# Will this change to a Trainium2 kernel pass its check?

The kernel runs 3 model parts in a row (vith, stable3, phimoe) on the 8 cores of one Trainium2 chip. It is written with Tile and Bass and kept as a source tree under src/, which a build step joins into one file. The check builds it, runs it in the instruction-level simulator with the race detector on, and compares the outputs with a reference. The source before the change passes.

## The change

~~~diff
--- a/src/schedule.py
+++ b/src/schedule.py
@@ -48,7 +48,8 @@
     for g in c.GROUPS:
         ln2.open_exchanges(env, g)
         ln2.clear(env, g)
-    attn.run(env, fold.Bias(env, (attend.MIX, *attend.WEIGHTS)).steps())
+    bias = fold.Bias(env, (attend.MIX, 0, 1)).steps()
+    attn.run(env, bias[0:5])
     for g in c.GROUPS:
         oproj.begin(env, g)
     for n in range(3):
@@ -61,7 +62,9 @@
     oproj.piece(env, c.R, 1)
     oproj.piece(env, c.R, 2)
     h2 = ln2.normalize(env, c.R)
-    warm.pe(env, 20, 0)
+    for step in bias[5:]:
+        step()
+    warm.pe(env, 10, 2)
     up.run(env, c.Z, [lambda: ln2.turned(env, c.R, h2), lambda: ln2.keep(env, c.R)], fold.weight_steps(env),
            lambda last: env.stream.start(moe_load.up(env, 0), after=last))
     lm_hand.open_exchanges(env)
--- a/src/stable3/plan.py
+++ b/src/stable3/plan.py
@@ -4,7 +4,7 @@
 BUFFERS = (
     Buf("stable3.w_lo", (P, 3, c.KT, c.WIDTH), BF16, "start", "stable3.first"),
     Buf("stable3.w_hi", (P, 3, c.KT, c.WIDTH), BF16, "start", "vith.down.z"),
-    Buf("stable3.b_cols", (P, 2 * c.KT, 32), BF16, "start", "vith.qkv"),
+    Buf("stable3.b_cols", (P, 2 * c.KT, 32), BF16, "start", "vith.up.z"),
     Buf("stable3.bias", (P, 3 * c.WIDTH), BF16, "start", "stable3.first"),
     Buf("stable3.w_o", (P, 3, c.DIM), BF16, "start", "phimoe.hand"),
     Buf("stable3.trig", (P, 2, c.TILES, c.ROPE), BF16, "start", "stable3.first"),
~~~

## Review

The diff moves part of the fold.Bias steps from attn.run to after ln2.normalize in src/schedule.py and lengthens stable3.b_cols in src/stable3/plan.py to the stage vith.up.z. What stands around both hunks of src/schedule.py, in which order do the stages run, and what else lies between the old and the new place of the bias steps?

~~~text
$ cat -n src/schedule.py | sed -n '1,80p'
1	import concourse.bass as bass
2	from concourse import mybir
3	from src.common import attend, consts, warm
4	from src.common.arena import Arena
5	from src.common.consts import Consts
6	from src.common.rank0 import Rank0
7	from src.common.stream import Stream
8	from src.phimoe import config as mc, hand as moe_hand, layer as moe, load as moe_load, plan as moe_plan, route
9	from src.stable3 import fold, hand as lm_hand, layer, load as lm_load, oproj as lm_oproj, plan as lm_plan, reduce as lm_reduce
10	from src.vith import attn, config as c, down, front, ln2, load, oproj, plan, reduce, up
11	PE, ACT, DVE, POOL = (getattr(mybir.EngineType, name) for name in ("PE", "Activation", "DVE", "Pool"))
12	SBUF_BYTES = 205 * 1024
13	def run(env, stack):
14	    tc, nc = env.tc, env.nc
15	    bufs = consts.BUFFERS + warm.BUFFERS + plan.BUFFERS + lm_plan.BUFFERS + moe_plan.BUFFERS
16	    sbuf = stack.enter_context(tc.tile_pool(name="arena", bufs=1))
17	    psum = stack.enter_context(tc.tile_pool(name="banks", bufs=1, space=bass.MemoryType.PSUM))
18	    env.small = stack.enter_context(tc.tile_pool(name="small", bufs=4))
19	    env.arena = Arena(sbuf, psum, bufs, SBUF_BYTES)
20	    print("arena peak", env.arena.peak)
21	    env.stream, env.rank0, env.moves = Stream(env), Rank0(env), {}
22	    env.x1, env.x1_parts, env.h2T_all, env.hidT, env.got, env.y0, env.got_mix, env.got3, env.w_in = {}, {}, {}, {}, {}, {}, {}, {}, {}
23	    with tc.manual_schedule(engines={PE, ACT, DVE, POOL}):
24	        begin(env)
25	        vith(env)
26	        stable3(env)
27	        phimoe(env)
28	def begin(env):
29	    env.consts = k = Consts(env)
30	    warm.begin(env)
31	    env.stream.start([k.columns_load(0)] + load.first(env) + [k.columns_load(1)] + lm_load.qkv(env) + load.rest(env) + lm_load.rest(env)
32	                     + moe_load.gates(env))
33	    load.own_rows(env)
34	    env.qkT = env.place("vith.qkT")
35	    attend.pad(env, env.qkT, 2)
36	    k.make_columns(0)
37	    warm.pe(env, 22, 7)
38	    front.begin(env)
39	def constants(env):
40	    env.consts.rest()
41	    env.consts.make_columns(1)
42	    fold.columns(env)
43	    for g in c.GROUPS:
44	        attn.open_exchange(env, g)
45	    route.constants(env)
46	def vith(env):
47	    front.run(env, constants)
48	    for g in c.GROUPS:
49	        ln2.open_exchanges(env, g)
50	        ln2.clear(env, g)
51	    attn.run(env, fold.Bias(env, (attend.MIX, *attend.WEIGHTS)).steps())
52	    for g in c.GROUPS:
53	        oproj.begin(env, g)
54	    for n in range(3):
55	        oproj.piece(env, c.Z, n)
56	    h2 = ln2.normalize(env, c.Z)
57	    oproj.piece(env, c.R, 0)
58	    ln2.turned(env, c.Z, h2)
59	    down.open_exchanges(env, c.Z)
60	    ln2.keep(env, c.Z)
61	    oproj.piece(env, c.R, 1)
62	    oproj.piece(env, c.R, 2)
63	    h2 = ln2.normalize(env, c.R)
64	    warm.pe(env, 20, 0)
65	    up.run(env, c.Z, [lambda: ln2.turned(env, c.R, h2), lambda: ln2.keep(env, c.R)], fold.weight_steps(env),
66	           lambda last: env.stream.start(moe_load.up(env, 0), after=last))
67	    lm_hand.open_exchanges(env)
68	    down.open_exchanges(env, c.R)
69	    layer.begin(env)
70	    sums = reduce.Reduce(env, c.Z, (0, 1, 2))
71	    down.run(env, c.Z, [lambda m=m: sums.begin(m) for m in range(3)])
72	    up.run(env, c.R)
73	    moe.prepare(env)
74	    for m in range(3):
75	        sums.finish(m)
76	    warm.pe(env, 8, 3)
77	    lm_hand.run(env, env.y0[c.Z][0:c.Z.own, :], (6, 7))
78	    down.run(env, c.R)
79	    warm.pe(env, 8, 6)
80	def stable3(env):
~~~

src/schedule.py lines 51 to 66 showed the order: attn.run with the bias steps, oproj pieces, ln2.normalize for R, warm.pe, then up.run for Z with fold.weight_steps; the new loop stands before warm.pe. In src/stable3/fold.py, how many steps does Bias make, which banks does the tuple choose, and which tiles does each step read and write?

~~~text
$ cat -n src/stable3/fold.py | sed -n '1,75p'
1	from concourse import mybir
2	from src.common import mm
3	from src.common.env import F32
4	from src.stable3 import config as c
5	OP = mybir.AluOpType
6	ACT = mybir.ActivationFunctionType
7	STRIP = 32
8	def columns(env):
9	    b = env.b_cols = env.place("stable3.b_cols")
10	    env.nc.gpsimd.memset(b[:], 0.0)
11	    at = env.consts.first_column("stable3_b_a")
12	    env.nc.gpsimd.tensor_copy(b[:, :, 0], env.consts.columns[:, at:at + 2 * c.KT])
13	class Bias:
14	    def __init__(self, env, banks):
15	        self.env, self.banks = env, banks
16	        self.rows = env.bias3 = env.place("stable3.bias")
17	    def steps(self):
18	        return [lambda n=n, m=m: self._step(n, m) for n in range(3) for m in range(5)]
19	    def _step(self, n, m):
20	        env = self.env
21	        if m == 0:
22	            self.ps = env.bank(self.banks[n], [128, c.WIDTH], F32, "bias3")
23	        for x in range(4):
24	            k = 5 * x + m
25	            w = (env.w_lo, env.w_hi)[k // c.KT][:, n, k % c.KT, :]
26	            env.nc.tensor.matmul(self.ps[x * STRIP:(x + 1) * STRIP, :], env.b_cols[:, k, :], w, start=m == 0, stop=m == 4)
27	        if m == 4:
28	            mm.copy(env, "act", self.rows[:, n * c.WIDTH:(n + 1) * c.WIDTH], self.ps[:])
29	def weight_steps(env):
30	    return [lambda k=k: _weight(env, k) for k in range(c.KT)]
31	def _weight(env, k):
32	    lo, hi, gain = env.w_lo[:, :, k, :], env.w_hi[:, :, k, :], env.consts.column
33	    env.nc.scalar.activation(lo, lo, ACT.Copy, scale=gain("stable3_g_a", k))
34	    env.nc.vector.scalar_tensor_tensor(lo, hi, gain("stable3_g_a", c.KT + k), lo, op0=OP.mult, op1=OP.add)
~~~

src/stable3/fold.py lines 18 to 28 showed fifteen steps, five for each n, one bank for each n, reads of b_cols, w_lo and w_hi and an Act copy into stable3.bias; lines 29 to 34 overwrite w_lo afterwards. The hazards are b_cols sharing bytes to vith.up.z, banks 0 and 1, fewer fillers in attn.run, and the w_lo order. What does the plan in the diff's third hunk place, and until which stages?

~~~text
$ cat -n src/stable3/plan.py | sed -n '1,60p'
1	from src.common.arena import Buf
2	from src.common.env import BF16, F32, P
3	from src.stable3 import config as c
4	BUFFERS = (
5	    Buf("stable3.w_lo", (P, 3, c.KT, c.WIDTH), BF16, "start", "stable3.first"),
6	    Buf("stable3.w_hi", (P, 3, c.KT, c.WIDTH), BF16, "start", "vith.down.z"),
7	    Buf("stable3.b_cols", (P, 2 * c.KT, 32), BF16, "start", "vith.qkv"),
8	    Buf("stable3.bias", (P, 3 * c.WIDTH), BF16, "start", "stable3.first"),
9	    Buf("stable3.w_o", (P, 3, c.DIM), BF16, "start", "phimoe.hand"),
10	    Buf("stable3.trig", (P, 2, c.TILES, c.ROPE), BF16, "start", "stable3.first"),
11	    Buf("stable3.zn", (c.OWN, c.HALF), BF16, "stable3.hand", "stable3.hand"),
12	    Buf("stable3.zT", (P, c.KT // 2, c.OWN), BF16, "stable3.hand", "stable3.hand", 2),
13	    Buf("stable3.zT_all", (P, 8, c.KT // 2, c.OWN), BF16, "vith.up.z", "stable3.qkv", 2),
14	    Buf("stable3.hT", (P, c.KT, P), BF16, "stable3.hand", "stable3.first", c.TILES),
15	    Buf("stable3.qk", (P, 2 * c.HEADS, c.HD), BF16, "stable3.qkv", "stable3.first", 4),
16	    Buf("stable3.turned", (P, 4, 2 * c.HEADS, c.ROPE), BF16, "stable3.qkv", "stable3.first", 2),
17	    Buf("stable3.v", (P, c.TILES, c.HEADS, c.HD + 1), BF16, "vith.down.z", "stable3.attn"),
18	    Buf("stable3.qkT", (P, 2 * c.HEADS, c.TOKENS), BF16, "vith.down.z", "stable3.attn"),
19	    Buf("stable3.pT", (P, c.HEADS, c.PT[-1]), BF16, "stable3.first", "stable3.attn"),
20	    Buf("stable3.mix", (P, c.WIDTH), BF16, "stable3.first", "stable3.attn", 2),
21	    Buf("stable3.mixT", (P, 3, c.TOKENS), BF16, "vith.down.z", "phimoe.hand"),
22	    Buf("stable3.part.0", (P, 2, c.DIM // 2), BF16, "stable3.first", "phimoe.hand", 2),
23	    Buf("stable3.got.0", (P, 2, c.DIM // 2), BF16, "vith.up.r", "phimoe.hand", 2),
24	    Buf("stable3.part.1", (P, 2, c.DIM // 2), BF16, "stable3.attn", "stable3.reduce", 2),
25	    Buf("stable3.got.1", (P, 2, c.DIM // 2), BF16, "stable3.first", "stable3.reduce", 2),
26	    Buf("stable3.y1.0", (P, c.DIM), BF16, "stable3.first", "phimoe.reduce"),
27	    Buf("stable3.y1.1", (P, c.DIM), BF16, "stable3.reduce", "phimoe.reduce"),
28	)
~~~

The step code in src/stable3/fold.py takes each bank through env.bank with a number from the tuple, and the new tuple names banks 0 and 1 for n of 1 and 2. Which lines of src/ take or define banks, which files use bank numbers 0 and 1, and where are MIX and WEIGHTS of attend set?

~~~text
$ grep -rnE '\.bank\(|def bank|MIX\b|WEIGHTS\b|BANKS?\b' src
src/stable3/reduce.py:14:            ps = env.bank(banks[(3 * side + n) % len(banks)], [32, width], name="y1")
src/stable3/config.py:7:MIX = ((0, 128), (128, 128), (256, 64))
src/stable3/hand.py:16:        zT, pt = env.place("stable3.zT", x), env.bank(banks[x], [128, N, c.OWN], BF16, "zT")
src/stable3/attn.py:17:        ps = env.bank(attend.SCORES[n], [128, PAIR, 512], name="s_tr3")
src/stable3/attn.py:24:        ps = self.env.bank(bank, [128, PAIR, 256], name="max_row3")
src/stable3/attn.py:35:        ps = env.bank(attend.WEIGHTS[j % 2], [128, PAIR, 256], name="s_rt3")
src/stable3/attn.py:50:        ps = env.bank(bank, [128, c.HEADS, c.HD + 1], name="mix3")
src/stable3/attn.py:57:        pt = env.bank(bank, [128, 3, 128], BF16, "mixT3")
src/stable3/attn.py:58:        for n, (at, width) in enumerate(c.MIX):
src/stable3/fold.py:22:            self.ps = env.bank(self.banks[n], [128, c.WIDTH], F32, "bias3")
src/stable3/qkv.py:12:            ps[n] = env.bank(self.banks[n], [128, c.WIDTH], name="qkv3")
src/stable3/qkv.py:24:        pt = env.bank(bank, [c.HD, 2 * c.HEADS, 128], BF16, "qkT3")
src/stable3/oproj.py:15:            ps = env.bank(banks[(2 * n + i) % len(banks)], [128, width], name="o3")
src/schedule.py:51:    attn.run(env, fold.Bias(env, (attend.MIX, *attend.WEIGHTS)).steps())
src/common/warm.py:8:    ps = env.bank(bank, [P, 512], name="warm")
src/common/arena.py:5:BANK = 2048
src/common/arena.py:60:    def bank(self, first, shape, dtype, name="ps"):
src/common/arena.py:63:        return self.psum.tile(list(shape), dtype, name=label, tag=label, offset=first * BANK)
src/common/env.py:22:    def bank(self, first, shape, dtype=F32, name="ps"):
src/common/env.py:23:        return self.arena.bank(first, shape, dtype, name)
src/common/attend.py:8:SCORES, WEIGHTS, ROWS, MIX = (0, 2), (4, 5), 6, 7
src/vith/down.py:4:BANKS = (4, 5, 7)
src/vith/down.py:13:            ps = env.bank(BANKS[(g.tiles * m + n) % 3], [128, width], name="down")
src/vith/reduce.py:11:        ps, cols = env.bank(self.banks[m], [g.own, width], name="y0"), slice(at, at + width)
src/vith/ln2.py:24:        ps = [env.bank(bank, [128, n, g.own], BF16, "h2T") for bank in (6 if g is c.Z else 2, 7)]
src/vith/front.py:22:        ps = [env.bank(TURN[first // 4 + odd], [128, len(ks) // 2, 256], BF16, "hT") for odd in range(2)]
src/vith/front.py:30:    nc, ps = env.nc, env.bank(QKV[i % 2], [128, c.QKV], name="qkv")
src/vith/front.py:40:    pt = env.bank(HEADS[i % 2], [c.HD, 4, 128], BF16, "qkT")
src/vith/attn.py:20:        ps = env.bank(attend.SCORES[n % 2], [128, 2, 512], name="s_tr")
src/vith/attn.py:26:        ps = env.bank(attend.ROWS, [128, len(self.heads), g.tokens], name="max_row")
src/vith/attn.py:34:        ps = env.bank(attend.WEIGHTS[j % 2], [128, n, self.g.tokens], name="s_rt")
src/vith/attn.py:44:        ps = env.bank((attend.MIX, attend.SCORES[0])[n % 2], [128, c.HEADS, c.HD + 1], name="mix")
src/vith/attn.py:51:        pA, pB = (env.bank(attend.SCORES[1] + x, [128, 128], BF16, "mixT") for x in range(2))
src/vith/up.py:5:BANKS = {c.Z: (6, 0, 1, 3, 4), c.R: (6, 3, 6, 3, 6)}
src/vith/up.py:14:            self.ps[f] = env.bank(BANKS[g][f], [128, 8, g.own], name="up")
src/vith/oproj.py:3:    env.x1[g] = [env.bank((0 if g is c.Z else 3) + n, [g.own, width], name="x1") for n, (_, width) in enumerate(c.cuts())]
src/phimoe/expert.py:8:        ps = env.bank(banks[first // 4 % len(banks)], [128, 4, 2 * c.CHUNK], name="hT3")
src/phimoe/expert.py:19:    ps = env.bank(bank, [128, c.FT, c.CHUNK], name="up3")
src/phimoe/expert.py:30:    ps = env.bank(bank, [2 * c.CHUNK, 512], name="down3")
src/phimoe/expert.py:37:    ps = env.bank(bank, [128, 512], name="back3")
(43 lines in all)
~~~

The grep gave banks 0 to 2 to x1 of Z in src/vith/oproj.py, banks 6, 0, 1, 3, 4 to up of Z, and its bank maker is src/common/arena.py line 60; src/stable3/plan.py line 7 ended b_cols at vith.qkv. How does src/common/arena.py place buffers over stages?

~~~text
$ cat -n src/common/arena.py | sed -n '1,70p'
1	import random
2	from dataclasses import dataclass
3	from concourse import mybir
4	from src.common import clock
5	BANK = 2048
6	GRAIN = 64
7	@dataclass(frozen=True)
8	class Buf:
9	    name: str
10	    shape: tuple
11	    dtype: object
12	    first: str
13	    last: str
14	    copies: int = 1
15	    @property
16	    def bytes(self):
17	        n = mybir.dt.size(self.dtype)
18	        for d in self.shape[1:]:
19	            n *= d
20	        return -(-n // GRAIN) * GRAIN
21	    @property
22	    def life(self):
23	        return clock.at(self.first), clock.at(self.last)
24	def _fit(bufs):
25	    placed, offsets = [], {}
26	    for b in bufs:
27	        size, (lo, hi) = b.bytes * b.copies, b.life
28	        assert lo <= hi, f"{b.name}: lives backwards"
29	        at = 0
30	        for o, n in sorted((o, n) for o, n, (s, e) in placed if s <= hi and lo <= e):
31	            if at + size <= o:
32	                break
33	            at = max(at, o + n)
34	        placed.append((at, size, (lo, hi)))
35	        offsets[b.name] = at
36	    return offsets, max(o + n for o, n, _ in placed)
37	def solve(bufs, limit):
38	    rng = random.Random(1)
39	    by_size = sorted(bufs, key=lambda b: (-b.bytes * b.copies, b.name))
40	    best = _fit(by_size)
41	    for _ in range(400):
42	        if best[1] <= limit:
43	            break
44	        best = min(best, _fit(sorted(by_size, key=lambda b: -b.bytes * b.copies * rng.uniform(0.5, 2))), key=lambda f: f[1])
45	    assert best[1] <= limit, f"the buffers need {best[1]} bytes of {limit}"
46	    return best
47	class Arena:
48	    def __init__(self, sbuf, psum, bufs, limit):
49	        self.sbuf, self.psum = sbuf, psum
50	        self.bufs = {b.name: b for b in bufs}
51	        assert len(self.bufs) == len(bufs), "two buffers of one name"
52	        self.offsets, self.peak = solve(bufs, limit)
53	        self.count = 0
54	    def place(self, name, copy=0):
55	        b = self.bufs[name]
56	        assert 0 <= copy < b.copies
57	        self.count += 1
58	        label = f"{name.replace('.', '_')}_{self.count}"
59	        return self.sbuf.tile(list(b.shape), b.dtype, name=label, tag=label, offset=self.offsets[name] + copy * b.bytes)
60	    def bank(self, first, shape, dtype, name="ps"):
61	        self.count += 1
62	        label = f"{name}_{self.count}"
63	        return self.psum.tile(list(shape), dtype, name=label, tag=label, offset=first * BANK)
~~~

src/common/arena.py lines 24 to 36 showed that buffers whose stage intervals do not meet may share bytes. Line 4 names clock and line 23 its function at. Which stages exist in src/common/clock.py, and where do vith.qkv and vith.up.z stand among them?

~~~text
$ grep -rnE . src/common/clock.py
1:STAGES = (
2:    "start",
3:    "vith.qkv", "vith.attn.z", "vith.attn.r",
4:    "vith.oproj.z", "vith.ln2.z", "vith.oproj.r", "vith.ln2.r",
5:    "vith.up.z", "vith.down.z", "vith.up.r", "vith.reduce.z", "stable3.hand", "vith.down.r",
6:    "stable3.qkv", "stable3.first", "stable3.attn", "phimoe.hand",
7:    "phimoe.up", "stable3.reduce", "phimoe.down", "phimoe.reduce",
8:    "end",
9:)
10:def at(stage):
11:    return STAGES.index(stage)
~~~

src/common/arena.py line 30 lets buffers with disjoint stage intervals share bytes, and line 45 refuses a peak above the limit. Which buffers does src/ declare, with what stages and sizes, so that the neighbours of b_cols can be weighed?

~~~text
$ grep -rnE '\bBuf\("(vith|phimoe|consts|common|warm|const|k)|^    Buf\("[^s]|Buf\(f"|^(DIM|KT|FT|WIDTH|HEADS|HD|QKV|TOKENS|TILES|OWN|HALF|CHUNK|PT|ROPE|Z|R|GROUPS|FF|LOCAL|HID)\b.*=|arena peak|^[A-Z_, ]+ = ' src
src/main.py:5:ALL = ("core_a", "core_b", "hbm")
src/stable3/config.py:1:TOKENS, DIM, HALF = 512, 2560, 1280
src/stable3/config.py:2:TILES, KT = 4, HALF // 128
src/stable3/config.py:3:HEADS, HD, ROPE = 4, 80, 10
src/stable3/config.py:4:WIDTH = HEADS * HD
src/stable3/config.py:5:EPS, SCALE = 1e-6, 0.111803399
src/stable3/config.py:6:OWN = 64
src/stable3/config.py:7:MIX = ((0, 128), (128, 128), (256, 64))
src/stable3/config.py:8:PT = (0, 512, 896, 1152, 1280)
src/stable3/hand.py:6:N = c.KT // 2
src/stable3/layer.py:5:ACT = mybir.ActivationFunctionType
src/stable3/layer.py:6:OUT = (4, 5, 6, 7)
src/stable3/attn.py:4:PAIR = 2
src/stable3/plan.py:4:BUFFERS = (
src/stable3/fold.py:5:OP = mybir.AluOpType
src/stable3/fold.py:6:ACT = mybir.ActivationFunctionType
src/stable3/fold.py:7:STRIP = 32
src/stable3/oproj.py:4:CUTS = ((0, 512), (512, 512), (1024, 256))
src/schedule.py:11:PE, ACT, DVE, POOL = (getattr(mybir.EngineType, name) for name in ("PE", "Activation", "DVE", "Pool"))
src/schedule.py:12:SBUF_BYTES = 205 * 1024
src/schedule.py:20:    print("arena peak", env.arena.peak)
src/common/mm.py:3:ACT = mybir.ActivationFunctionType
src/common/clock.py:1:STAGES = (
src/common/norm.py:3:OP = mybir.AluOpType
src/common/norm.py:4:ACT = mybir.ActivationFunctionType
src/common/rank0.py:5:POOL, SP = mybir.EngineType.Pool, mybir.EngineType.SP
src/common/rank0.py:6:ARMS = 128
src/common/warm.py:3:BUFFERS = (Buf("warm", (P, 512), BF16, "start", "end"),)
src/common/arena.py:5:BANK = 2048
src/common/arena.py:6:GRAIN = 64
src/common/consts.py:5:OP = mybir.AluOpType
src/common/consts.py:6:MASKED = -1.0e30
src/common/consts.py:7:COLUMNS = (
src/common/consts.py:11:WIDTH = sum(n for _, n in COLUMNS)
src/common/consts.py:12:SEL, EARLY = 48, 2
src/common/consts.py:13:BUFFERS = (
src/common/consts.py:14:    Buf("ident", (P, P), BF16, "start", "end"),
src/common/consts.py:15:    Buf("neg_ident", (P, P), BF16, "start", "stable3.attn"),
src/common/consts.py:16:    Buf("ones", (1, P), BF16, "start", "end"),
src/common/consts.py:17:    Buf("neg_half", (P, 1), F32, "start", "end"),
(124 lines in all)
~~~

src/common/clock.py lines 2 to 9 put vith.up.z after vith.ln2.r, so the new end stage covers the loop's place by name; the grep for buffers stopped at forty lines, before the vith buffers. Which buffers does src/vith declare, with what bytes and stages?

~~~text
$ grep -rnE 'Buf\(|^[A-Z_]+(, [A-Z_]+)* = |Group\(|wait_early|steps|fillers' src/vith
src/vith/down.py:4:BANKS = (4, 5, 7)
src/vith/config.py:2:TOKENS, DIM = 768, 1280
src/vith/config.py:3:TILES, KT = TOKENS // 128, DIM // 128
src/vith/config.py:4:HEADS, HD = 2, 80
src/vith/config.py:5:QKV = 3 * HEADS * HD
src/vith/config.py:6:FF, FT = 640, 5
src/vith/config.py:7:EPS, SCALE = 1e-6, 0.111803399
src/vith/config.py:24:Z, R = Group("z", 2, 4), Group("r", 0, 2)
src/vith/config.py:25:GROUPS = (Z, R)
src/vith/front.py:4:TURN, QKV, HEADS = (0, 1, 2, 7), (3, 4), (5, 6)
src/vith/attn.py:6:ACT = mybir.ActivationFunctionType
src/vith/attn.py:63:def run(env, fillers):
src/vith/attn.py:66:    attend.weave(z0.fronts(), fillers)
src/vith/plan.py:4:ONCE = (
src/vith/plan.py:5:    Buf("vith.x", (P, c.DIM), BF16, "start", "vith.qkv", 6),
src/vith/plan.py:6:    Buf("vith.xn", (P, c.DIM), BF16, "vith.qkv", "vith.qkv", 4),
src/vith/plan.py:7:    Buf("vith.hT", (P, c.KT, c.TOKENS), BF16, "vith.qkv", "vith.qkv"),
src/vith/plan.py:8:    Buf("vith.w_qkv", (P, 3, c.KT, 160), BF16, "start", "vith.qkv"),
src/vith/plan.py:9:    Buf("vith.b_qkv", (1, c.QKV), BF16, "start", "vith.qkv"),
src/vith/plan.py:10:    Buf("vith.qk", (P, 320), BF16, "vith.qkv", "vith.qkv", 3),
src/vith/plan.py:11:    Buf("vith.v", (P, c.TILES, c.HEADS, c.HD + 1), BF16, "vith.qkv", "vith.attn.r"),
src/vith/plan.py:12:    Buf("vith.qkT", (P, 4, c.TOKENS), BF16, "start", "vith.attn.r"),
src/vith/plan.py:13:    Buf("vith.mix", (P, 160), BF16, "vith.attn.z", "vith.attn.r", 3),
src/vith/plan.py:14:    Buf("vith.w_oA", (P, 8, c.DIM), BF16, "start", "vith.oproj.r"),
src/vith/plan.py:15:    Buf("vith.w_oB", (P, 2, c.DIM), BF16, "start", "vith.oproj.r"),
src/vith/plan.py:16:    Buf("vith.b_o", (1, c.DIM), BF16, "start", "vith.oproj.r"),
src/vith/plan.py:17:    Buf("vith.b_down", (64, c.DIM), BF16, "start", "vith.up.z"),
src/vith/plan.py:18:    Buf("vith.w_up", (P, c.KT, c.FF), BF16, "start", "vith.up.r"),
src/vith/plan.py:19:    Buf("vith.w_down", (P, c.FT, c.DIM), BF16, "start", "vith.down.r"),
src/vith/plan.py:27:        Buf(g.buf("pT"), (P, c.HEADS, c.TILES, g.tokens), BF16, "vith.attn.z", at("attn")),
src/vith/plan.py:28:        Buf(g.buf("mixA"), (P, 8, g.own), BF16, at("attn"), at("oproj")),
src/vith/plan.py:29:        Buf(g.buf("mixB"), (32, 8, g.own), BF16, at("attn"), at("oproj")),
src/vith/plan.py:30:        Buf(g.buf("gotA"), (P, 8, g.own), BF16, "start", at("oproj")),
src/vith/plan.py:31:        Buf(g.buf("gotB"), (P, 2, g.own), BF16, "start", at("oproj")),
src/vith/plan.py:32:        Buf(g.buf("x_own"), (g.own, c.DIM), BF16, "start", at("oproj")),
src/vith/plan.py:33:        Buf(g.buf("x1_hi"), (P, c.DIM), BF16, "vith.attn.z", at("reduce")),
src/vith/plan.py:34:        Buf(g.buf("x1_lo"), (P, c.DIM), BF16, "vith.attn.z", at("reduce")),
src/vith/plan.py:35:        Buf(g.buf("h2"), (g.own, c.DIM), BF16, at("ln2"), turned),
src/vith/plan.py:36:        Buf(g.buf("h2T"), (P, c.KT // 2, g.own), BF16, at("ln2"), turned, 2),
src/vith/plan.py:37:        Buf(g.buf("h2T_all"), (P, 8, c.KT // 2, g.own), BF16, "vith.attn.z", at("up"), 2),
(52 lines in all)
~~~

src/vith/plan.py lines 33 to 37 start x1_hi, x1_lo and h2T_all at vith.attn.z, inside the new interval of b_cols, so those cannot share its bytes; later buffers stay open. The bank hazard remains: src/vith/oproj.py line 3 gives x1 of Z banks 0 to 2. Where does src/vith/ln2.py read x1, before or after keep for Z, and what does turned do with bank 2?

~~~text
$ cat -n src/vith/ln2.py | sed -n '1,60p'
1	from src.common import mm, norm, turn
2	from src.common.env import BF16
3	from src.common.exchange import Exchange
4	from src.vith import config as c
5	def normalize(env, g):
6	    mean, rstd = norm.stats_of(env, [[x[:] for x in env.x1[g]]], c.EPS)
7	    h2 = env.place(g.buf("h2"))
8	    shift = norm.shift_of(env, mean, rstd)
9	    for n, (at, width) in enumerate(c.cuts()):
10	        out, x = h2[:, at:at + width], env.x1[g][n][:]
11	        if n == 0:
12	            norm.apply(env, "act", out, x, rstd, shift)
13	        else:
14	            norm.normalize(env, out, x, mean, rstd)
15	    return h2
16	def open_exchanges(env, g):
17	    env.h2T_all[g] = [env.place(g.buf("h2T_all"), x) for x in range(2)]
18	    for x in range(2):
19	        env.moves[g, "h2T", x] = Exchange(env, env.h2T_all[g][x])
20	def turned(env, g, h2):
21	    n = c.KT // 2
22	    for x in range(2):
23	        h2T = env.place(g.buf("h2T"), x)
24	        ps = [env.bank(bank, [128, n, g.own], BF16, "h2T") for bank in (6 if g is c.Z else 2, 7)]
25	        for k in range(n):
26	            turn.block(env, ps[k % 2][:, k, :], turn.features(h2, c.KT, n * x + k))
27	        for k in range(n):
28	            norm.gain_bias(env, "act" if k % 2 else "dve", h2T[:, k, :], ps[k % 2][:, k, :],
29	                           env.consts.column("vith_g_m", n * x + k), env.consts.column("vith_b_m", n * x + k))
30	        env.moves[g, "h2T", x].gather(h2T, "R p k j -> S p R k j")
31	def keep(env, g):
32	    hi, lo = env.x1_parts[g]
33	    for n, (at, width) in enumerate(c.cuts()):
34	        cols = (slice(0, g.own), slice(at, at + width))
35	        mm.copy(env, "act", hi[cols], env.x1[g][n][:])
36	        env.nc.vector.tensor_sub(lo[cols], env.x1[g][n][:], hi[cols])
37	    own = slice(0, g.own)
38	    env.nc.vector.tensor_add(lo[own, :], lo[own, :], env.b_down[own, :])
39	def clear(env, g):
40	    env.x1_parts[g] = env.place(g.buf("x1_hi")), env.place(g.buf("x1_lo"))
41	    for part in env.x1_parts[g]:
42	        for row in (32, 64):
43	            if row >= g.own:
44	                env.nc.gpsimd.memset(part[row:row * 2, :], 0.0)
~~~

src/vith/ln2.py lines 33 to 38 show keep copying x1 out by Act and vector, and src/schedule.py line 60 puts it for Z ahead of the new loop, so banks 0 to 2 are read first; line 24 gives turned for R banks 2 and 7. Which vith buffers, declared after line 19 of src/vith/plan.py, start after vith.up.z and could take the bytes of b_cols before the loop?

~~~text
$ cat -n src/vith/plan.py | sed -n '20,60p'
20	)
21	def _group(g):
22	    def at(stage):
23	        return "stable3.qkv" if (stage, g) == ("reduce", c.R) else f"vith.{stage}.{g.name}"
24	    last = "stable3.reduce" if g is c.Z else "phimoe.hand"
25	    turned = at("ln2") if g is c.Z else "vith.up.z"
26	    return (
27	        Buf(g.buf("pT"), (P, c.HEADS, c.TILES, g.tokens), BF16, "vith.attn.z", at("attn")),
28	        Buf(g.buf("mixA"), (P, 8, g.own), BF16, at("attn"), at("oproj")),
29	        Buf(g.buf("mixB"), (32, 8, g.own), BF16, at("attn"), at("oproj")),
30	        Buf(g.buf("gotA"), (P, 8, g.own), BF16, "start", at("oproj")),
31	        Buf(g.buf("gotB"), (P, 2, g.own), BF16, "start", at("oproj")),
32	        Buf(g.buf("x_own"), (g.own, c.DIM), BF16, "start", at("oproj")),
33	        Buf(g.buf("x1_hi"), (P, c.DIM), BF16, "vith.attn.z", at("reduce")),
34	        Buf(g.buf("x1_lo"), (P, c.DIM), BF16, "vith.attn.z", at("reduce")),
35	        Buf(g.buf("h2"), (g.own, c.DIM), BF16, at("ln2"), turned),
36	        Buf(g.buf("h2T"), (P, c.KT // 2, g.own), BF16, at("ln2"), turned, 2),
37	        Buf(g.buf("h2T_all"), (P, 8, c.KT // 2, g.own), BF16, "vith.attn.z", at("up"), 2),
38	        Buf(g.buf("hidT"), (P, c.FT, g.tokens), BF16, at("up"), at("down")),
39	        Buf(g.buf("part"), (P, g.tiles, 512), BF16, at("down"), at("reduce"), 3),
40	        Buf(g.buf("got"), (P, g.tiles, 512), BF16, "vith.ln2.z", at("reduce"), 3),
41	        Buf(g.buf("y0"), (P, c.DIM), BF16, "vith.ln2.r", last),
42	    )
43	BUFFERS = ONCE + _group(c.Z) + _group(c.R)
~~~

src/vith/plan.py lines 38 to 41 showed got and y0 starting at vith.ln2.z and vith.ln2.r, inside the new interval of b_cols, so they are kept apart from it. The memory sum stays open: phimoe weights are loaded around up.run per src/schedule.py line 66. Which phimoe buffers live at vith.attn.z to vith.up.z, and how large are they?

~~~text
$ grep -rnE 'Buf\(|^[A-Z]+(, [A-Z]+)* = [0-9A-Z]' src/phimoe
src/phimoe/config.py:1:TOKENS, DIM, KT = 256, 2048, 16
src/phimoe/config.py:2:EXPERTS, FF = 2, 448
src/phimoe/config.py:3:CHUNK, CHUNKS = 64, TOKENS // 64
src/phimoe/config.py:4:EPS = 1e-6
src/phimoe/config.py:5:OWN = 32
src/phimoe/config.py:6:FT = 7
src/phimoe/config.py:7:HALVES = 2
src/phimoe/config.py:8:HALF = DIM // HALVES
src/phimoe/plan.py:7:    Buf("phimoe.w_in.0", (P, c.KT, 2 * c.FF), BF16, "vith.up.z", "phimoe.up"),
src/phimoe/plan.py:8:    Buf("phimoe.w_in.1", (P, c.KT, 2 * c.FF), BF16, "stable3.first", "phimoe.up"),
src/phimoe/plan.py:9:    Buf("phimoe.w_down", (P, 4, c.DIM // 4), BF16, "phimoe.hand", "phimoe.down", 4 * c.EXPERTS),
src/phimoe/plan.py:10:    Buf("phimoe.gates", (P, 2, c.EXPERTS), BF16, "start", "phimoe.down"),
src/phimoe/plan.py:11:    Buf("phimoe.route", (P, 6, 2, c.EXPERTS), F32, "vith.up.z", "phimoe.down"),
src/phimoe/plan.py:12:    Buf("phimoe.upper", (P, P), BF16, "start", "vith.down.z"),
src/phimoe/plan.py:13:    Buf("phimoe.all_ones", (P, P), BF16, "start", "vith.down.z"),
src/phimoe/plan.py:14:    Buf("phimoe.iota", (P, c.CHUNK), F32, "start", "phimoe.down"),
src/phimoe/plan.py:15:    Buf("phimoe.sel", (P, 2, SLOTS), BF16, "vith.up.z", "phimoe.down", 2),
src/phimoe/plan.py:16:    Buf("phimoe.spread", (P, 2, SLOTS), BF16, "vith.up.z", "phimoe.down"),
src/phimoe/plan.py:17:    Buf("phimoe.back", (SLOTS, 2, P), BF16, "vith.up.z", "phimoe.down", 2),
src/phimoe/plan.py:18:    Buf("phimoe.flag", (1, 1), mybir.dt.int32, "vith.up.z", "phimoe.down"),
src/phimoe/plan.py:19:    Buf("phimoe.hn", (c.OWN, c.DIM), BF16, "phimoe.hand", "phimoe.hand"),
src/phimoe/plan.py:20:    Buf("phimoe.h_all", (P, 2, c.DIM), BF16, "stable3.first", "phimoe.down"),
src/phimoe/plan.py:21:    Buf("phimoe.hT", (P, c.KT, SLOTS), BF16, "phimoe.up", "phimoe.down"),
src/phimoe/plan.py:22:    Buf("phimoe.silu", (P, 4, c.CHUNK), F32, "phimoe.up", "phimoe.down", c.EXPERTS),
src/phimoe/plan.py:23:    Buf("phimoe.hid", (P, 4, c.CHUNK), BF16, "phimoe.up", "phimoe.down", 2 * c.EXPERTS),
src/phimoe/plan.py:24:    Buf("phimoe.y", (SLOTS, c.DIM), BF16, "phimoe.up", "phimoe.down"),
src/phimoe/plan.py:25:    Buf("phimoe.extra", (P, 2, c.DIM), BF16, "phimoe.up", "phimoe.down"),
src/phimoe/plan.py:26:    Buf("phimoe.part", (P, 2, c.HALF), BF16, "phimoe.down", "phimoe.reduce", c.HALVES),
src/phimoe/plan.py:27:    Buf("phimoe.got", (P, 2, c.HALF), BF16, "stable3.first", "phimoe.reduce", c.HALVES),
src/phimoe/plan.py:28:    Buf("phimoe.y2", (c.OWN, c.HALF), BF16, "phimoe.reduce", "phimoe.reduce", c.HALVES),
~~~

No line printed so far shows the arena peak. The exact room for the 1280 bytes of b_cols and the handling of five fillers by weave therefore stay open. The lines read close the bytes, bank and weight-order hazards in program order. Does the changed kernel pass the check?

## Verdict

1. The change leaves five bias steps (n = 0) in attn.run and runs ten after ln2.normalize for R; the new tuple in src/schedule.py names banks 0 and 1 for them.
2. Bytes: b_cols formerly ended at vith.qkv. The new end, vith.up.z, lies after vith.ln2.r (src/common/clock.py:2-9), and src/common/arena.py:30 separates buffers whose intervals meet. h2T_all, got, y0 (src/vith/plan.py:37-41) and w_in.0 (src/phimoe/plan.py:7) meet it, so none of these shares its bytes. w_lo and w_hi live longer (src/stable3/plan.py:5-6).
3. Banks: x1 of Z holds 0 to 2 (src/vith/oproj.py:3). keep for Z copies it out (src/vith/ln2.py:33-36) at src/schedule.py:60, ahead of the loop. x1 of R lies in 3 to 5. Bank 2 of the new warm.pe is free likewise; turned for R and up take 2, 0 and 1 later. Tile likely adds the waits between successive tiles.
4. Weights: weight_steps overwrites w_lo (fold.py:32-34) inside up.run, still after the bias matmuls in program order.
5. Open: arena room. b_cols needs 2 * 10 * 32 * 2 = 1280 bytes in more stages; the peak was not seen, but large vith.qkv buffers have ended there, so it likely fits. Also open: weave with five fillers and the internals of up.run, both likely harmless.
6. The risk that weighs most is reuse of b_cols before the last matmul; the longer interval closes it. The kernel passes.

Forecast: passes.

## The check

~~~text
tile_stack_vith_stable3_phimoe.py: 44 modules, 1491 lines
Relative error of output 0 in the simulator: 3.467e-03
Relative error of output 1 in the simulator: 5.079e-03
Relative error of output 2 in the simulator: 6.134e-03
1 passed
~~~

## What the pass rests on

The check passed with the longer interval of b_cols; the peak and the weave question were not shown. One choice on which safety may rest is that end stage in src/stable3/plan.py line 7, from the third hunk. What does Tile do when a tile is placed at an offset over an older one that is still read later?

~~~text
$ grep -rnE 'overlap|releas|still live|waiting for tile slot|potentially conflicting' docs
(library or docs, not printed)
~~~

The hits pointed to docs/trainium-docs/programming-models/02-tile.md lines 36 to 71, where line 48 says that tiles placed by offset may overlap and that the first write waits for earlier tiles. What does that page say of how long the first write waits when a newer tile takes the bytes of an older tile?

~~~text
$ cat -n docs/trainium-docs/programming-models/02-tile.md | sed -n '44,60p'
(library or docs, not printed)
~~~

Line 48 of the page says, of tiles placed by offset, that the first write to one is held back until the last use of those written before it on the same bytes. Another guard is the order of the bias loop before fold.weight_steps, which overwrites w_lo. Does src/vith/up.py run every weight step within up.run, and which banks does it hold when it returns?

~~~text
$ cat -n src/vith/up.py | sed -n '1,60p'
1	from concourse import mybir
2	from src.common import mm
3	from src.vith import config as c
4	ACT = mybir.ActivationFunctionType
5	BANKS = {c.Z: (6, 0, 1, 3, 4), c.R: (6, 3, 6, 3, 6)}
6	class Up:
7	    def __init__(self, env, g):
8	        self.env, self.g = env, g
9	        env.hidT[g] = env.place(g.buf("hidT"))
10	        self.ps = {}
11	    def half(self, f, x):
12	        env, g, n = self.env, self.g, c.KT // 2
13	        if x == 0:
14	            self.ps[f] = env.bank(BANKS[g][f], [128, 8, g.own], name="up")
15	        w = env.w_up[:].rearrange("p k (m f) -> p k f m", f=c.FT)
16	        for k in range(n):
17	            self.last = env.nc.tensor.matmul(self.ps[f][:], w[:, n * x + k, f, :], env.h2T_all[g][x][:, :, k, :], start=x == 0 and k == 0, stop=x == 1 and k == n - 1)
18	    def gelu(self, f):
19	        g = self.g
20	        out = self.env.hidT[g][:, f, :].rearrange("p (i s b) -> p s i b", i=g.tiles, s=8)
21	        self.env.nc.scalar.activation(out, self.ps[f][:].rearrange("p s (i b) -> p s i b", b=16), ACT.Gelu_apprx_tanh,
22	                                      bias=self.env.consts.column("vith_b_up", f))
23	def run(env, g, between=(), fillers=(), middle=None):
24	    up, fillers = Up(env, g), list(fillers)
25	    if g is c.R:
26	        for f in range(c.FT):
27	            up.half(f, 0)
28	            up.half(f, 1)
29	            up.gelu(f)
30	        return
31	    for x in range(2):
32	        for f in range(c.FT):
33	            up.half(f, x)
34	            if x == 0 and f < len(between):
35	                between[f]()
36	            if x == 1:
37	                up.gelu(f)
38	            if fillers:
39	                fillers.pop(0)()
40	        if x == 0 and middle:
41	            middle(up.last)
42	    for filler in fillers:
43	        filler()
~~~

src/vith/up.py lines 38 to 43 answered yes: run pops each filler or runs the rest, and lines 36 and 37 read each up bank before it returns, banks 0 and 1 among them. Does the kernel still match the reference if the ten bias steps follow up.run for Z and so read w_lo after the fold?

The program order of the bias loop before up.run guards w_lo. The bias matmuls (src/stable3/fold.py:25-26) need the raw weights, while weight_steps (fold.py:32-34) replaces w_lo in place by the two gained halves added together, and up.run performs those steps. With the loop behind up.run, Tile orders the reads after the overwrite, so no race or stop should appear. The columns for n = 1 and 2 of stable3.bias should then hold products with folded weights, and the kernel should fail with wrong values in an output.

~~~diff
--- a/src/schedule.py
+++ b/src/schedule.py
@@ -62,11 +62,11 @@
     oproj.piece(env, c.R, 1)
     oproj.piece(env, c.R, 2)
     h2 = ln2.normalize(env, c.R)
-    for step in bias[5:]:
-        step()
     warm.pe(env, 10, 2)
     up.run(env, c.Z, [lambda: ln2.turned(env, c.R, h2), lambda: ln2.keep(env, c.R)], fold.weight_steps(env),
            lambda last: env.stream.start(moe_load.up(env, 0), after=last))
+    for step in bias[5:]:
+        step()
     lm_hand.open_exchanges(env)
     down.open_exchanges(env, c.R)
     layer.begin(env)
~~~

The build and the run should finish without a race or a deadlock, and the comparison with the reference should fail by wrong values, likely in output 1, because the bias for n = 1 and 2 would come from folded w_lo.

~~~text
tile_stack_vith_stable3_phimoe.py: 44 modules, 1491 lines
Relative error of output 0 in the simulator: 3.467e-03
Relative error of output 1 in the simulator: 8.898e-02
Relative error of output 2 in the simulator: 9.132e-02
E   AssertionError: relative error 8.898078e-02 > 2e-2 in output 1
E   assert 0.08898078353210657 < 0.02
1 failed
~~~

## Why

In src/schedule.py the moved bias steps still stand ahead of up.run for Z. Their matmuls in src/stable3/fold.py read w_lo, and weight_steps, performed inside up.run, overwrites w_lo in place with the sum of the two gained halves. The changed kernel passed; with the ten steps placed after up.run, output 1 had a relative error of 8.898e-02 against the limit of 2e-2, and no race or deadlock was printed. The runs do not isolate the longer interval of stable3.b_cols in src/stable3/plan.py, nor the choice of banks 0 and 1, so neither is shown to be needed. Here the versions that passed had all fifteen bias steps ahead of the in-place fold of w_lo, and the version with ten of them behind it gave wrong values.

Read before the verdict: src/schedule.py:1-80, src/stable3/fold.py:1-75, src/stable3/plan.py:1-60, src/common/arena.py:1-70, src/vith/ln2.py:1-60, src/vith/plan.py:20-60.
